# Will this change to a Trainium2 kernel pass its check?

The kernel runs 3 model parts in a row (whispe, codegen350, persimmon) on the 8 cores of one Trainium2 chip. It is written with Tile and Bass and kept as a source tree under src/, which a build step joins into one file. The check builds it, runs it in the instruction-level simulator with the race detector on, and compares the outputs with a reference. The source before the change passes.

## The change

~~~diff
--- a/src/common/ffn.py
+++ b/src/common/ffn.py
@@ -14,8 +14,8 @@
         per = 512 // n
         blocks = h.shape[2]
         for first in range(0, self.hid.shape[1], group):
-            ps = k.banks.f32(self.name, self.bank + first // per, group // per)
-            at = [ps[:, i // per, n * (i % per) : n * (i % per + 1)] for i in range(group)]
+            ps = [k.banks.f32(f"{self.name}{i}", self.bank + first // per + i) for i in range(group // per)]
+            at = [ps[i // per][:, 0, n * (i % per) : n * (i % per + 1)] for i in range(group)]
             for kb in range(blocks):
                 if self.before and first == 0:
                     self.before(kb)
@@ -24,8 +24,8 @@
                         at[i], lhsT=self.w[:, kb, PARTS * m : PARTS * (m + 1)], rhs=h[:, :, kb, :],
                         start=kb == 0 and i % per == 0, stop=kb == blocks - 1, skip_group_check=per > 1,
                     )
-                    if kb == blocks - 1:
-                        self.ready.append((m, at[i]))
+                    if kb == blocks - 1 and i % per == per - 1:
+                        self.ready += [(m - d, at[i - d]) for d in reversed(range(per))]
                     yield
     def step(self, count):
         for _ in range(count):
--- a/src/persimmon/plan.py
+++ b/src/persimmon/plan.py
@@ -9,7 +9,7 @@
 WORK = [
     Buffer("p.z", (64, 1024), BF16, "p.norm", "p.norm"),
     Buffer("p.zl", (128, 8, 32), BF16, "p.norm", "p.up"),
-    Buffer("p.row", (1, 1024), F32, "w.out", "w.out"),
+    Buffer("p.row", (1, 1024), F32, "c.qkv", "c.qkv"),
     Buffer("p.part2", (128, 1024), BF16, "w.up", "c.norm"),
     Buffer("p.relu", (128, 2, 256), F32, "p.up", "p.up"),
     Buffer("p.hid", (128, 8, 256), BF16, "p.up", "p.down"),
--- a/src/schedule.py
+++ b/src/schedule.py
@@ -56,7 +56,8 @@
 def behind_tile(k, j):
     if j:
         w_down.send(k, 0 if j == 1 else j, j + 1)
-        p_fold.weights(k, 3 + j)
+    if j < 3:
+        p_fold.weights(k, 2 + j)
 def nothing():
     pass
 def run(k):
@@ -70,7 +71,7 @@
     c_rotary.tables(k)
     w_out.prepare(k)
     fold = p_fold.Fold(k, 6)
-    fold.step(12)
+    fold.step(4)
     w_out.project(k, w.LEAD, 2)
     fold.step(10)
     w_out.measure(k, w.LEAD)
@@ -79,29 +80,27 @@
     w_out.project(k, w.TRAIL, 0)
     fold.step(10)
     w_out.measure(k, w.TRAIL)
-    fold.turn(4)
-    w_up.start(k, w.LEAD, "e.h0", 4, 2).run()
+    w_up.start(k, w.LEAD, "e.h0", 2, 2).run()
     k.take("p.part2")
     fold_weights(k, range(2))
     w_out.send(k, w.TRAIL, 2, "e.h1", "w.hl1")
     w_out.keep(k, w.TRAIL)
     k.stream.run_behind(p_plan.DOWN_LOADS[:2], k["w.arrived0"])
-    fold_weights(k, range(2, 4))
-    w_down.run(k, LEAD, (2, 4, 6, 2), lambda j: behind_tile(k, j))
-    trail = w_up.start(k, w.TRAIL, "e.h1", 0, 4)
-    trail.run()
+    w_down.run(k, LEAD, (0, 2, 4, 0), lambda j: behind_tile(k, j))
+    w_up.start(k, w.TRAIL, "e.h1", 2, 4).run()
     k.nc.scalar.preload_act_table_set(EXP_SET)
     k.take_rows("w.y", w.MINE)
-    w_hand.total(k, w.LEAD, LEAD, 2)
+    w_hand.total(k, w.LEAD, LEAD, 0)
     c_norm.norm(k)
-    w_down.run(k, TRAIL, (4, 6), lambda j: None)
+    w_down.run(k, TRAIL, (2, 4), lambda j: None)
     c_norm.send(k, 0)
-    fold_weights(k, range(7, 8))
+    fold_weights(k, range(5, 8))
     w_hand.store(k, w.LEAD)
     c_attend.prepare(k)
     k.take_rows("c.y", c.MINE.stop)
-    warm(k, 7, 24)
-    c_qkv.project(k, 4)
+    fold.step(8)
+    warm(k, 5, 14)
+    c_qkv.project(k, 1)
     k.stream.run_behind(p_plan.DOWN_LOADS[2:], k["c.arrived"])
     w_down.send(k, 4, 6, k["c.arrived"])
     w_hand.to_rank0(k, w.LEAD)
@@ -109,6 +108,7 @@
     lead.step(4)
     c_qkv.turns(k, 2, lambda: lead.step(10))
     c_qkv.values(k, 4)
+    fold.turn(5)
     c_attend.maxima(k, 1, lambda: lead.step(4))
     lead.step(32)
     c_attend.weights(k, 1, lambda: trail.step(6))
~~~

## Review

The change moves fold steps, PSUM bank numbers and the window of p.row. In what order does src/schedule.py place the calls up to line 80, and which helpers does it define?

~~~text
$ cat -n src/schedule.py | sed -n '1,80p'
1	from src.codegen350 import attend as c_attend
2	from src.codegen350 import config as c
3	from src.codegen350 import down as c_down
4	from src.codegen350 import ffn_up as c_up
5	from src.codegen350 import hand_over as c_hand
6	from src.codegen350 import norm_in as c_norm
7	from src.codegen350 import plan as c_plan
8	from src.codegen350 import qkv as c_qkv
9	from src.codegen350 import rotary as c_rotary
10	from src.common import landing
11	from src.common.norms import EXP_SET
12	from src.common.transpose import warm
13	from src.persimmon import down as p_down
14	from src.persimmon import ffn_up as p_up
15	from src.persimmon import finish as p_finish
16	from src.persimmon import fold as p_fold
17	from src.persimmon import norm_in as p_norm
18	from src.persimmon import plan as p_plan
19	from src.whispe import attend as w_attend
20	from src.whispe import config as w
21	from src.whispe import ffn_down as w_down
22	from src.whispe import ffn_up as w_up
23	from src.whispe import hand_over as w_hand
24	from src.whispe import norm_in as w_norm
25	from src.whispe import out_proj as w_out
26	from src.whispe import plan as w_plan
27	from src.whispe import qkv as w_qkv
28	STAGES = (
29	    "start", "w.norm", "w.qkv", "w.values", "w.attend", "w.out", "w.up", "w.down", "w.hand", "c.norm", "w.late", "c.qkv", 
30	    "c.attend", "c.up", "c.down", "w.last", "c.hand", "p.norm", "c.late", "p.up", "p.down", "p.finish", "end",
31	)
32	LEAD, TRAIL = range(4), range(4, 6)
33	C_LEAD, C_TRAIL = range(2, 4), range(2)
34	def shards():
35	    return {**w_plan.SHARDS, **c_plan.SHARDS, **p_plan.SHARDS}
36	def buffers(tables):
37	    weights = [*w_plan.WEIGHTS, *c_plan.WEIGHTS, *p_plan.WEIGHTS]
38	    return [*tables, *landing.BUFFERS, *weights, *w_plan.WORK, *c_plan.WORK, *p_plan.WORK]
39	def load(k):
40	    group = []
41	    w_norm.load(k)
42	    for one in (w_qkv.load, w_out.load, w_hand.load, c_norm.load, c_hand.load, p_finish.load):
43	        one(k, group)
44	    k.nc.scalar.preload_act_table_set(EXP_SET)
45	    k.stream.run(w_plan.LOADS)
46	    k.stream.small(k.nc.sync, group)
47	    k.stream.run(c_plan.LOADS)
48	    for one in (w_up.load, c_up.load, p_up.load):
49	        one(k)
50	    w_attend.prepare(k)
51	    k.take_rows("w.xl", w.MINE)
52	    k.consts.late()
53	def fold_weights(k, blocks):
54	    for fb in blocks:
55	        p_fold.weights(k, fb)
56	def behind_tile(k, j):
57	    if j:
58	        w_down.send(k, 0 if j == 1 else j, j + 1)
59	        p_fold.weights(k, 3 + j)
60	def nothing():
61	    pass
62	def run(k):
63	    w_norm.run(k, w_qkv.Projections(k).step)
64	    k.stream.run(p_plan.UP_LOADS)
65	    k.local_rows(k["w.xl"], k.ins["whispe_x"], w.TILES)
66	    c_rotary.load(k)
67	    p_norm.load(k)
68	    w_attend.run(k)
69	    k.consts.selectors()
70	    c_rotary.tables(k)
71	    w_out.prepare(k)
72	    fold = p_fold.Fold(k, 6)
73	    fold.step(12)
74	    w_out.project(k, w.LEAD, 2)
75	    fold.step(10)
76	    w_out.measure(k, w.LEAD)
77	    w_out.send(k, w.LEAD, 4, "e.h0", "w.hl0")
78	    w_out.keep(k, w.LEAD)
79	    w_out.project(k, w.TRAIL, 0)
80	    fold.step(10)
~~~

The fold of src/persimmon/fold.py is stepped at lines 73, 75 and 80 of src/schedule.py. How many steps does the fold hold, which PSUM banks does it use, and where does it write p.row and p.part2?

~~~text
$ cat -n src/persimmon/fold.py | sed -n '1,80p'
1	from src.common.types import ALU, F32, PARTS
2	BLOCKS, HALVES = 8, 2
3	def block(k, half, fb):
4	    return k[f"p.wup{2 * half + fb // 4}"][:, fb % 4, :]
5	class Fold:
6	    def __init__(self, k, bank):
7	        self.k, self.row = k, k.banks.pair("p_row", bank)
8	        self.products = self._products()
9	    def _products(self):
10	        k, last = self.k, HALVES * BLOCKS - 1
11	        for i in range(last + 1):
12	            half, fb = divmod(i, BLOCKS)
13	            for n, ps in enumerate(self.row):
14	                k.nc.tensor.matmul(
15	                    ps[:1, 0, :], lhsT=k["p.bm"][:, half, fb : fb + 1], rhs=block(k, half, fb)[:, 512 * n : 512 * (n + 1)],
16	                    start=i == 0, stop=i == last,
17	                )
18	                yield
19	    def step(self, count):
20	        for _ in range(count):
21	            next(self.products, None)
22	    def turn(self, bank):
23	        k, nc, row = self.k, self.k.nc, self.k.take("p.row")
24	        for n, ps in enumerate(self.row):
25	            nc.scalar.copy(out=row[:, 512 * n : 512 * (n + 1)], in_=ps[:1, 0, :])
26	        ps = k.banks.f32("p_column", bank)
27	        for m in range(BLOCKS):
28	            nc.tensor.matmul(
29	                ps[:, 0, m : m + 1], lhsT=row[:, PARTS * m : PARTS * (m + 1)], rhs=k.consts.one[:], start=True, stop=True
30	            )
31	        k.live["p.bias"] = k.small.tile([PARTS, BLOCKS], F32, name="p_bias", bufs=1)
32	        nc.vector.tensor_tensor(out=k["p.bias"][:], in0=ps[:, 0, :BLOCKS], in1=k["p.bup"][:], op=ALU.add)
33	def weights(k, fb):
34	    one, two, part = block(k, 0, fb), block(k, 1, fb), k["p.part2"]
35	    gains = [k["p.gm"][:, half, fb : fb + 1] for half in range(HALVES)]
36	    k.nc.vector.tensor_scalar(out=part[:], in0=two, scalar1=gains[1], scalar2=None, op0=ALU.mult)
37	    k.nc.vector.scalar_tensor_tensor(out=one, in0=one, scalar=gains[0], in1=part[:], op0=ALU.mult, op1=ALU.add)
~~~

Fold holds 32 matmuls; the old steps 12, 10, 10 and the new 4, 10, 10, 8 both sum to 32, but banks 6 and 7 may stay live up to fold.turn at c.qkv, and the last products read half 1 late. The fold calls banks.pair and banks.f32, whose rules have not been shown. Which files of src/ define them, and where are all the bank requests?

~~~text
$ grep -rnE 'banks\.|class Banks|def (pair|f32|bf16)' src
src/common/transpose.py:8:        ps = k.banks.f32(name, bank + half)
src/common/transpose.py:16:    ps = k.banks.f32("warm", bank)
src/common/banks.py:4:class Banks:
src/common/banks.py:7:    def f32(self, name, bank, count=1, parts=PARTS):
src/common/banks.py:10:    def pair(self, name, bank):
src/common/banks.py:12:    def bf16(self, name, bank, shape):
src/common/attention.py:23:        ps = k.banks.f32(f"{self.tag}_s", self._next("s"), self.wide)
src/common/attention.py:35:        ps = k.banks.f32(f"{self.tag}_row", self.banks["row"])
src/common/attention.py:44:        ps = k.banks.f32(f"{self.tag}_st", self._next("st"))
src/common/attention.py:63:        ps = k.banks.f32(f"{self.tag}_av", self.banks["av"])
src/common/ffn.py:17:            ps = k.banks.f32(self.name, self.bank + first // per, group // per)
src/common/ffn.py:44:        ps, at = k.banks.f32(name, bank + n), slice(512 * n, 512 * (n + 1))
src/whispe/norm_in.py:28:    ps = k.banks.f32("w_turn", 4 + fb % 4)
src/whispe/hand_over.py:8:    k.live[f"w.total{rows.start}"] = pair = k.banks.pair("w_sum", bank)
src/whispe/out_proj.py:17:    k.live[f"w.sum{rows.start}"] = pair = k.banks.pair("w_out", bank)
src/whispe/qkv.py:15:                self.ps[x] = k.banks.f32(f"w_{x}", half + 2 * i)
src/whispe/qkv.py:30:    ps = k.banks.f32("w_v", bank)
src/persimmon/ffn_up.py:12:        ps = [k.banks.f32("p_up", first // 2 + i) for i in range(2)]
src/persimmon/fold.py:7:        self.k, self.row = k, k.banks.pair("p_row", bank)
src/persimmon/fold.py:26:        ps = k.banks.f32("p_column", bank)
src/persimmon/finish.py:10:        cols, pair = slice(1024 * half, 1024 * (half + 1)), k.banks.pair("p_sum", 4 + 2 * half)
src/codegen350/hand_over.py:8:    k.live[f"c.total{rows.start}"] = pair = k.banks.pair("c_sum", bank)
src/codegen350/rotary.py:16:        ps = k.banks.bf16("c_angle", 6 + i, [PARTS, TILES, PARTS])
src/codegen350/rotary.py:22:    ps = k.banks.f32("c_swap", bank)
src/codegen350/qkv.py:9:    ps = [k.banks.f32(f"c_{x}", bank + i) for i, x in enumerate("qkv")]
src/codegen350/qkv.py:27:    nc, vt, v = k.nc, k.banks.bf16("c_vt", bank, [PARTS, TILES, PARTS]), k["c.v"]
~~~

The grep on banks pointed to src/common/banks.py; the bank rules stay open, as does the window of p.row, which moves to c.qkv. How does src/common/banks.py map a name and bank to memory?

~~~text
$ cat -n src/common/banks.py | sed -n '1,40p'
1	from src.common.types import BF16, F32, PARTS
2	BANK = 2048
3	WIDE = 512
4	class Banks:
5	    def __init__(self, pool):
6	        self.pool = pool
7	    def f32(self, name, bank, count=1, parts=PARTS):
8	        assert 0 <= bank and bank + count <= 8
9	        return self.pool.tile([parts, count, WIDE], F32, offset=bank * BANK, name=name)
10	    def pair(self, name, bank):
11	        return [self.f32(f"{name}{n}", bank + n) for n in range(2)]
12	    def bf16(self, name, bank, shape):
13	        return self.pool.tile(list(shape), BF16, offset=bank * BANK, name=name)
~~~

banks.py line 9 gives one tile per offset of bank times 2048. Moving p.row may shift other buffers. Which buffers are declared across src/?

~~~text
$ grep -rnE 'Buffer\(' src
src/main.py:14:    Buffer("k.ident", (128, 128), BF16, "start", "end"),
src/main.py:15:    Buffer("k.select", (128, 6, 96), BF16, "start", "end"),
src/main.py:16:    Buffer("k.swap", (128, 128), BF16, "start", "end"),
src/main.py:17:    Buffer("k.mask_q", (128, 128), BF16, "start", "end"),
src/main.py:18:    Buffer("k.mask_k", (128, 128), BF16, "start", "end"),
src/main.py:19:    Buffer("k.ones", (128, 512), BF16, "start", "end"),
src/main.py:20:    Buffer("k.rows", ROWS_SHAPE, BF16, "start", "end"),
src/common/landing.py:4:    Buffer("e.mix", (128, 768), BF16, "start", "end"),
src/common/landing.py:5:    Buffer("e.h0", (128, 4096), BF16, "start", "end"),
src/common/landing.py:6:    Buffer("e.h1", (128, 2048), BF16, "start", "end"),
src/common/landing.py:7:    Buffer("e.got", (128, 6144), BF16, "start", "end"),
src/whispe/plan.py:10:    Buffer("w.wq", (128, 8, 128), BF16, "start", "w.qkv"),
src/whispe/plan.py:11:    Buffer("w.wk", (128, 8, 128), BF16, "start", "w.qkv"),
src/whispe/plan.py:12:    Buffer("w.wv", (128, 8, 128), BF16, "start", "w.values"),
src/whispe/plan.py:13:    Buffer("w.wo", (128, 8, 1024), BF16, "start", "w.out"),
src/whispe/plan.py:14:    Buffer("w.wup", (128, 8, 512), BF16, "start", "w.late"),
src/whispe/plan.py:15:    Buffer("w.wdn", (128, 4, 1024), BF16, "start", "w.late"),
src/whispe/plan.py:18:    Buffer("w.x", (128, 6, 1024), BF16, "start", "w.norm"),
src/whispe/plan.py:19:    Buffer("w.xl", (128, 1024), BF16, "start", "w.out"),
src/whispe/plan.py:20:    Buffer("w.junk", (128, 1024), BF16, "start", "w.norm"),
src/whispe/plan.py:21:    Buffer("w.h", (128, 8, 768), BF16, "w.norm", "w.values"),
src/whispe/plan.py:22:    Buffer("w.q", (128, 2, 768), BF16, "start", "w.attend"),
src/whispe/plan.py:23:    Buffer("w.k", (128, 2, 768), BF16, "start", "w.attend"),
src/whispe/plan.py:24:    Buffer("w.v", (128, 2, 6, 128), BF16, "start", "w.attend"),
src/whispe/plan.py:25:    Buffer("w.p", (128, 2, 2, 6, 256), BF16, "w.attend", "w.attend"),
src/whispe/plan.py:26:    Buffer("w.mix", (128, 768), BF16, "w.attend", "w.out"),
src/whispe/plan.py:27:    Buffer("w.hi", (128, 1024), BF16, "w.out", "w.last"),
src/whispe/plan.py:28:    Buffer("w.lo", (128, 1024), BF16, "w.out", "w.last"),
src/whispe/plan.py:29:    Buffer("w.z", (96, 1024), BF16, "w.out", "w.out"),
src/whispe/plan.py:30:    Buffer("w.hl0", (128, 8, 64), BF16, "w.out", "w.late"),
src/whispe/plan.py:31:    Buffer("w.hl1", (128, 8, 32), BF16, "w.out", "w.late"),
src/whispe/plan.py:32:    Buffer("w.hid", (128, 4, 768), BF16, "w.up", "w.late"),
src/whispe/plan.py:33:    Buffer("w.part", (128, 6, 1024), BF16, "w.down", "w.late"),
src/whispe/plan.py:34:    Buffer("w.y", (128, 1024), BF16, "w.hand", "c.late"),
src/persimmon/plan.py:6:    *(Buffer(f"p.wup{i}", (128, 4, 1024), BF16, "w.qkv", "p.up") for i in range(4)),
src/persimmon/plan.py:7:    *(Buffer(f"p.wdn{i}", (128, 2, 2048), BF16, ("w.up", "c.qkv")[i // 2], "p.down") for i in range(4)),
src/persimmon/plan.py:10:    Buffer("p.z", (64, 1024), BF16, "p.norm", "p.norm"),
src/persimmon/plan.py:11:    Buffer("p.zl", (128, 8, 32), BF16, "p.norm", "p.up"),
src/persimmon/plan.py:12:    Buffer("p.row", (1, 1024), F32, "w.out", "w.out"),
src/persimmon/plan.py:13:    Buffer("p.part2", (128, 1024), BF16, "w.up", "c.norm"),
(66 lines in all)
~~~

Hazards so far: the w_sum pair at banks 0 and 1 against c_norm.send(k, 0); p_row at 6 and 7 up to the late fold.turn; buffers shifted by p.row; half 1 against later loads. Does w_hand.store read the pair after total?

~~~text
$ cat -n src/whispe/hand_over.py | sed -n '1,50p'
1	from src.common.finish import collect, copy_rows, reduce_rows
2	from src.common.finish import store as store_rows
3	from src.common.landing import partial
4	from src.common.params import row
5	def load(k, group):
6	    row(k, "w.bdn", k.ins["whispe_b_down"], group)
7	def total(k, rows, tiles, bank):
8	    k.live[f"w.total{rows.start}"] = pair = k.banks.pair("w_sum", bank)
9	    parts = [(j, partial(k, "e.got", 1024 * j, 1024)) for j in tiles]
10	    reduce_rows(k, pair, parts, rows, "w.bdn", (k["w.hi"], k["w.lo"]))
11	def store(k, rows):
12	    copy_rows(k, k["w.y"], k[f"w.total{rows.start}"], rows)
13	def to_rank0(k, rows):
14	    collect(k, k[f"e.w{rows.start}"], k["w.y"][rows, :])
15	def to_output(k, rows, tiles, after=None):
16	    store_rows(k, k[f"e.w{rows.start}"], k.outs[0], tiles.start, len(tiles), after)
~~~

c_norm.norm and c_norm.send are called between total and store. Which source do norm and send in src/codegen350/norm_in.py read, and which banks do they open?

~~~text
$ cat -n src/codegen350/norm_in.py | sed -n '1,50p'
1	from src.codegen350.config import MINE
2	from src.common.landing import hidden
3	from src.common.norms import RowNorm
4	from src.common.params import columns
5	from src.common.transpose import BLOCKS, turn_rows
6	def load(k, group):
7	    columns(k, "c.ga", k.ins["codegen350_g_a"], BLOCKS, group)
8	    columns(k, "c.ba", k.ins["codegen350_b_a"], BLOCKS, group)
9	def norm(k):
10	    RowNorm(k, k["w.total0"], MINE).write(k.take("c.z"))
11	def send(k, bank):
12	    own, to = k.take("c.hl"), hidden(k, "e.h0", 64)
13	    turn_rows(k, "c_turn", bank, own, k["c.z"], MINE, lambda half: k.exchange.gather_blocks(to, own[:], half))
~~~

send and warm go through src/common/transpose.py, whose line 8 opens bank plus half. How many banks do turn_rows and warm open, and does anything read warm's tile?

~~~text
$ cat -n src/common/transpose.py | sed -n '1,25p'
1	BLOCKS = 8
2	def turn(k, out, z, rows, block):
3	    src = z[rows, :].rearrange("t (p k) -> t k p", k=BLOCKS)[:, block, :]
4	    k.nc.tensor.matmul(out, lhsT=src, rhs=k.consts.ident[rows, rows], start=True, stop=True)
5	def turn_rows(k, name, bank, out, z, rows, send=None):
6	    n = rows.stop - rows.start
7	    for half in range(2):
8	        ps = k.banks.f32(name, bank + half)
9	        for i in range(BLOCKS // 2):
10	            turn(k, ps[:, 0, n * i : n * (i + 1)], z, rows, BLOCKS // 2 * half + i)
11	        at = slice(BLOCKS // 2 * half, BLOCKS // 2 * (half + 1))
12	        k.nc.vector.tensor_copy(out=out[:, at, :], in_=ps[:, 0, : n * BLOCKS // 2].rearrange("p (b t) -> p b t", t=n))
13	        if send:
14	            send(half)
15	def warm(k, bank, count):
16	    ps = k.banks.f32("warm", bank)
17	    for _ in range(count):
18	        k.nc.tensor.matmul(ps[:, 0, :], lhsT=k.consts.ones[:, :128], rhs=k.consts.ones[:], start=True, stop=True)
~~~

The lines show w_hand.store passes the w_sum pair to copy_rows, while total now opens banks 0 and 1 and c_norm.send(k, 0) opens the same two before store runs. What do reduce_rows and copy_rows in src/common/finish.py read and write?

~~~text
$ grep -rnE . src/common/finish.py
1:from src.common.banks import WIDE
2:from src.common.order import behind
3:from src.common.params import add_row
4:from src.common.types import SLICE
5:ROW = 2048
6:def send_partial(k, got, part, after=None):
7:    k.exchange.scatter(got, part, "R (S t) c -> S (R t) c", after)
8:def reduce_rows(k, pair, parts, rows, bias, residuals, at=0):
9:    nc, sel = k.nc, k.consts.select
10:    for n, ps in enumerate(pair):
11:        wide, out = slice(512 * n, 512 * (n + 1)), ps[rows, 0, :]
12:        add_row(k, out, bias, slice(at + wide.start, at + wide.stop), start=True, stop=False)
13:        for one in residuals:
14:            nc.tensor.matmul(out, lhsT=k.consts.ident[:, rows], rhs=one[:, wide], start=False, stop=False)
15:        for i, (j, got) in enumerate(parts):
16:            nc.tensor.matmul(out, lhsT=sel[:, j, rows], rhs=got[:, wide], start=False, stop=i == len(parts) - 1)
17:def collect(k, box, rows):
18:    k.exchange.gather(box[:, :, :], rows, "R p c -> S R p c")
19:def copy_rows(k, out, pair, rows):
20:    k.nc.vector.tensor_copy(out=out[rows, :WIDE], in_=pair[0][rows, 0, :])
21:    k.nc.scalar.copy(out=out[rows, WIDE:], in_=pair[1][rows, 0, :])
22:def store(k, box, out, first, tiles, after=None):
23:    view = out.rearrange("(j r t) c -> j t r c", r=8, t=SLICE)
24:    for i in range(tiles):
25:        rows = box[:, i * SLICE : (i + 1) * SLICE, :].rearrange("r t c -> t r c")
26:        dma = k.nc.sync.dma_start(out=view[first + i], in_=rows, max_dma_last_dim=ROW)
27:        if after is not None:
28:            behind(k, dma, after, "keeps the queues free for an exchange")
~~~

How an overlapping tile waits for an older one is not in src/common/banks.py. The pages in docs/ may state the rule for a tile that is read after another tile has taken its bytes. Which lines in docs/ speak of release, deadlock or an offset?

~~~text
$ grep -rnE '[Dd]eadlock|release|offset=|stale|overlap' docs
(library or docs, not printed)
~~~

Which sort of pool main.py hands to Banks has not been shown. How does src/ create the pools?

~~~text
$ grep -rnE . src/main.py
1:from concourse import mybir
2:from src import schedule
3:from src.common import landing
4:from src.common.arena import Arena, Buffer
5:from src.common.banks import Banks
6:from src.common.consts import Consts
7:from src.common.exchange import Exchange, open_exchange
8:from src.common.kit import Kit
9:from src.common.params import ROWS_SHAPE
10:from src.common.stream import Stream
11:from src.common.types import BF16
12:ORDERED = {mybir.EngineType.PE, mybir.EngineType.Activation, mybir.EngineType.DVE, mybir.EngineType.Pool}
13:TABLES = [
14:    Buffer("k.ident", (128, 128), BF16, "start", "end"),
15:    Buffer("k.select", (128, 6, 96), BF16, "start", "end"),
16:    Buffer("k.swap", (128, 128), BF16, "start", "end"),
17:    Buffer("k.mask_q", (128, 128), BF16, "start", "end"),
18:    Buffer("k.mask_k", (128, 128), BF16, "start", "end"),
19:    Buffer("k.ones", (128, 512), BF16, "start", "end"),
20:    Buffer("k.rows", ROWS_SHAPE, BF16, "start", "end"),
21:]
22:def input_shard_spec():
23:    return schedule.shards()
24:def tile_stack_whispe_codegen350_persimmon_kernel(tc, ins, outs):
25:    with tc.sbuf_pool(name="arena", bufs=1) as sbuf, tc.sbuf_pool(name="small", bufs=2) as small, tc.psum_pool(name="banks", bufs=1) as psum:
26:        k = Kit(tc, tc.nc, ins, outs, Arena(sbuf, schedule.buffers(TABLES), schedule.STAGES), Banks(psum), small)
27:        k.stream = Stream(k)
28:        with open_exchange(tc, landing.allocate(k), landing.SENDS) as handle, tc.manual_schedule(engines=ORDERED):
29:            k.exchange = Exchange(k, handle)
30:            k.consts = Consts(k)
31:            schedule.load(k)
32:            schedule.run(k)
~~~

main.py opens one PSUM pool with manual_schedule on PE, Activation, DVE and Pool; copy_rows reads the pair on DVE and Activation. docs/SKILL.md lines 167 and 169 point to the Tile page. What does it say of tiles at an offset?

~~~text
$ grep -rnE 'offset=|same bytes|older tile|earlier tile|last use' docs/trainium-docs/programming-models/02-tile.md
(library or docs, not printed)
~~~

Line 48 of the Tile page says that a tile placed with offset= gets its first write only once the tiles written before it on those bytes are used for the last time. With c_turn copied on DVE before the store of w_sum on DVE, does the check on the changed kernel stop on that cycle?

## Verdict

1. The change moves w_hand.total for LEAD from bank 2 to bank 0, so banks.pair puts w_sum0 and w_sum1 in banks 0 and 1. Before, they lay in 2 and 3, apart from c_norm.send(k, 0).
2. turn_rows (transpose.py lines 8 to 12) opens c_turn in bank 0, then 1, with PE matmuls copied out on DVE. w_hand.store comes later; copy_rows (finish.py lines 20 and 21) reads w_sum0 on DVE and w_sum1 on Activation.
3. Tile makes the first c_turn matmul wait for the last use of w_sum0, the DVE copy in store. main.py keeps DVE in program order, where the c_turn copy stands ahead of it and waits for that matmul. DVE waits for PE and PE for DVE: a cycle.
4. Fold: 4+10+10+8 = 32 products, before fold.turn. The last eight read half 1, which weights does not write. Nothing read opens banks 6 and 7 between the first product and fold.turn. The banks of w_attend were not read, but it runs earlier.
5. p.row at c.qkv likely finds room where w.hid and w.part died; ROWS_SHAPE was not read, so this is weighed as nearly closed.
6. The cycle in step 3 weighs most and comes out as deadlock.

Forecast: deadlock.

## The check

~~~text
tile_stack_whispe_codegen350_persimmon.py: 42 modules, 1300 lines
E   concourse.bass_interp.DeadlockException: Deadlock detected!
E   Tile c_turn_1155 (needed by I-1156, InstMatmult from src/common/transpose.py:4) is waiting for a slot of tag 'offset=0 bytes=2048 bufs=1 align_bytes=32' of pool 'banks' (bufs=1); all of that tag's slots are held by w_sum0_1101.
E   If the tiles on a line above must be live at the same time, raise bufs= for their tag or give some of them another tag.
E   If tiles on the same bytes must be live at the same time, give one of them other bytes, for example with offset= or a larger ring window.
Core 0 deadlocked waiting for tile slot c_turn_1155 (space=PSUM, bytes=262144, tag=Some("offset=0 bytes=2048 bufs=1 align_bytes=32_banks_101")) in I-1156
(cores stuck: [0]; every core's waits and its program are in check.log)
1 failed
~~~

## Finding the cause

The check stops at the build on c_turn waiting for w_sum0 at offset 0. Banks 2 and 3 were last opened by w_down's tile 4, copied out before send. Does the check pass with c_norm.send moved to bank 2?

The message names c_turn, needed by the matmul of transpose.py line 4, waiting for the slot at offset 0 that w_sum0 holds. The change gave w_hand.total for LEAD bank 0 instead of 2, while c_norm.send(k, 0) still opens banks 0 and 1. The first c_turn matmul on PE waits for the last reader of w_sum0, the DVE copy of copy_rows in w_hand.store (finish.py line 20). That store is called after c_norm.send, and DVE runs in program order, so the c_turn copy on DVE (transpose.py line 12) stands ahead of it and itself waits for the c_turn matmuls. PE and DVE wait for each other, and the scheduler refuses the kernel.

~~~diff
--- a/src/schedule.py
+++ b/src/schedule.py
@@ -93,7 +93,7 @@
     w_hand.total(k, w.LEAD, LEAD, 0)
     c_norm.norm(k)
     w_down.run(k, TRAIL, (2, 4), lambda j: None)
-    c_norm.send(k, 0)
+    c_norm.send(k, 2)
     fold_weights(k, range(5, 8))
     w_hand.store(k, w.LEAD)
     c_attend.prepare(k)
~~~

The kernel likely builds and passes: c_turn takes banks 2 and 3, whose w_down tile 4 is copied out by calls ahead of send, and w_sum stays in banks 0 and 1 until store, ahead of c_qkv.project at bank 1.

~~~text
tile_stack_whispe_codegen350_persimmon.py: 42 modules, 1300 lines
Relative error of output 0 in the simulator: 3.464e-03
Relative error of output 1 in the simulator: 4.918e-03
Relative error of output 2 in the simulator: 5.756e-03
1 passed
~~~

## Why

In src/schedule.py the change moved w_hand.total for LEAD from bank 2 to bank 0, so the w_sum pair lay in banks 0 and 1, which c_norm.send(k, 0) opens for c_turn before w_hand.store reads the pair. The build stopped with c_turn, needed by a matmul of src/common/transpose.py line 4, waiting for the slot at offset 0 held by w_sum0. The DVE copy of w_sum0 (src/common/finish.py line 20) stands behind the DVE copy of c_turn, which needs that matmul. With only c_norm.send moved to bank 2, the check passed. In these runs, the build failed where c_turn took the banks of the w_sum pair ahead of w_hand.store, and the check passed where the two lay in different banks.

Read before the verdict: src/schedule.py:1-80, src/persimmon/fold.py:1-80, src/common/banks.py:1-40, src/whispe/hand_over.py:1-50, src/codegen350/norm_in.py:1-50, src/common/transpose.py:1-25.
